# Will this change to a Trainium2 kernel pass its check?

The kernel runs 4 model parts in a row (deberta, fastc, griffin, zamba) on the 8 cores of one Trainium2 chip. It is written with Tile and Bass and kept as a source tree under src/, which a build step joins into one file. The check builds it, runs it in the instruction-level simulator with the race detector on, and compares the outputs with a reference. The source before the change passes.

## The change

~~~diff
--- a/src/fastc/plan.py
+++ b/src/fastc/plan.py
@@ -33,7 +33,8 @@
 ]
 PREPARED = "vrows1 fropein frope4 cols1 rope rot"
 FIRST_PART = "y0 fx fnorm fhT fhid fraw ft1 ft2 f_qT f_diag f_rows cols1 rope rot"
-MAIN = "fx ftmp fnorm fhT fhid f_qT fu fu2 fsig fmix fmixT wide_g wide_b f_p0 f_p1 f_pt0 f_pt1 y1 f_keys f_values f_diag f_rows edge cols1"
+ATTENTION = "fx f_qT fmix fmixT wide_g wide_b f_p0 f_p1 f_pt0 f_pt1 f_keys f_values f_rows cols1"
+REST = "fx ftmp fnorm fhT fhid fu fu2 fsig wide_g wide_b y1 f_diag f_rows edge cols1"
 def row(k, name):
     i = ROWS.index(name)
     at = 32 * (i % 3)
--- a/src/griffin/config.py
+++ b/src/griffin/config.py
@@ -8,7 +8,7 @@
 FF = 384
 EPS = 1e-6
 FIRST = 24
-WUY, WRI, WO, GATE, UP, DOWN = 0, 1, 2, 3, 4, 5
+WUY, WRI, GU, UD = 0, 1, 2, 3
 PART = 96
 COLS = dict(g_a=0, g_m=8, b_y=16, b_u=17, rate=18, b_r=19, b_i=20, b_o=21, b_yb=22, b_ub=23, rateb=24, b_rb=25, b_ib=26, taps=27, tapsb=31)
 
--- a/src/griffin/gates.py
+++ b/src/griffin/gates.py
@@ -1,6 +1,7 @@
 from concourse import mybir
-from src.griffin.config import A, B, FIRST, KC, N, WRI
+from src.griffin.config import A, B, KC, N, WRI
 from src.griffin.load import constant
+from src.griffin.plan import part
 ALU = mybir.AluOpType
 ACT = mybir.ActivationFunctionType
 SIZES = (A, B)
@@ -9,10 +10,8 @@
 def gates(k, n, ws):
     p, a, v, g = n
     nc = k.nc
-    slot = ws.slots[(FIRST + WRI) % len(ws.slots)]
-    part = lambda at, n: slot[:, at : at + KC * n].rearrange("p (c n) -> p c n", n=n)
     for j, (at, width) in enumerate(((2 * KC * A, 2 * B), (0, A), (KC * A, A))):
-        w = part(at, width)
+        w = part(ws, WRI, at, KC, width)
         for c in range(KC):
             mm = nc.tensor.matmul(k.bank(j)[0:width, :], lhsT=w[:, c, :], rhs=block(k, "u", c), start=c == 0, stop=c == KC - 1)
         mm.then_inc(k.pe, 1)
--- a/src/griffin/load.py
+++ b/src/griffin/load.py
@@ -1,6 +1,7 @@
 from concourse import mybir
 from src.common.vectors import by128
-from src.griffin.config import A, B, CH, COLS, FF, FIRST, GATE, TAPS, UP, WUY
+from src.griffin.config import A, B, CH, COLS, TAPS, WUY
+from src.griffin.plan import gate, part, up
 ALU = mybir.AluOpType
 ACT = mybir.ActivationFunctionType
 def rows(k):
@@ -38,9 +39,7 @@
             k.nc.vector.tensor_scalar(out=k[name][0:size, j, :], in0=k["ident"][0:size, 0:size], scalar1=k["cols2"][0:size, c : c + 1], scalar2=None, op0=ALU.mult).then_inc(k.dve, 1)
     return p, a, v + 8, g
 def in_views(ws):
-    slot = ws.slots[(FIRST + WUY) % len(ws.slots)]
-    part = lambda at, n: slot[:, at : at + 8 * n].rearrange("p (c n) -> p c n", n=n)
-    return part(0, A), part(8 * A, A), part(16 * A, 2 * B)
+    return part(ws, WUY, 0, 8, A), part(ws, WUY, 8 * A, 8, A), part(ws, WUY, 16 * A, 8, 2 * B)
 def fold_in(k, n, ws):
     p, a, v, g = n
     nc = k.nc
@@ -55,10 +54,9 @@
     return p, a, v + 24, g
 def fold_mlp(k, n, ws):
     p, a, v, g = n
-    for i in (GATE, UP):
-        w = ws.view(FIRST + i, 8, FF)
-        for c in range(8):
-            gain = k["cols2"][:, COLS["g_m"] + c : COLS["g_m"] + c + 1]
-            k.nc.vector.tensor_scalar(out=w[:, c, :], in0=w[:, c, :], scalar1=gain, scalar2=None, op0=ALU.mult).then_inc(k.dve, 1)
+    for c in range(8):
+        gain = k["cols2"][:, COLS["g_m"] + c : COLS["g_m"] + c + 1]
+        for w in (gate(ws, c), up(ws, c)):
+            k.nc.vector.tensor_scalar(out=w, in0=w, scalar1=gain, scalar2=None, op0=ALU.mult).then_inc(k.dve, 1)
     return p, a, v + 16, g
 
--- a/src/griffin/mlp.py
+++ b/src/griffin/mlp.py
@@ -1,14 +1,14 @@
 from concourse import mybir
-from src.griffin.config import D, DOWN, FF, FIRST, GATE, N, UP
+from src.griffin.config import D, FF, UD
+from src.griffin.plan import gate, part, up
 ALU = mybir.AluOpType
 ACT = mybir.ActivationFunctionType
 def hidden(k, n, m, ws, done):
     p, a, v, g = n
     nc, at, rs = k.nc, 2 * m, k["g_rs"][:]
-    for j, load in enumerate((GATE, UP)):
-        w = ws.view(FIRST + load, 8, FF)
+    for j, w in enumerate((gate, up)):
         for c in range(8):
-            mm = nc.tensor.matmul(k.bank(at + j), lhsT=w[:, c, m * 128 : m * 128 + 128], rhs=k["g_x2"][:, c, :], start=c == 0, stop=c == 7)
+            mm = nc.tensor.matmul(k.bank(at + j), lhsT=w(ws, c)[:, m * 128 : m * 128 + 128], rhs=k["g_x2"][:, c, :], start=c == 0, stop=c == 7)
         mm.then_inc(k.pe, 1)
     if m == 0:
         nc.tensor.matmul(k.bank(7), lhsT=k["ones32"][0:8, :], rhs=k["g_ss8"][:], start=True, stop=True).then_inc(k.pe, 1)
@@ -31,7 +31,7 @@
     return p + (3 if m == 0 else 2), a + 1, v + 3, g
 def down(k, n, ws, done):
     p, a, v, g = n
-    nc, w, ps = k.nc, ws.view(FIRST + DOWN, 24, 128), k.bank(6)
+    nc, w, ps = k.nc, part(ws, UD, 4 * FF, 24, 128), k.bank(6)
     for m in range(3):
         for r in range(8):
             mm = nc.tensor.matmul(ps, lhsT=w[:, 3 * r + m, :], rhs=k[f"g_hid{m}"][:, r, :], start=m == r == 0, stop=m == 2 and r == 7)
--- a/src/griffin/outproj.py
+++ b/src/griffin/outproj.py
@@ -1,11 +1,12 @@
 from concourse import mybir
-from src.griffin.config import COLS, FIRST, KC, N, WO
+from src.griffin.config import COLS, KC, N, WUY
 from src.griffin.gates import block
+from src.griffin.plan import AT_O, part
 ALU = mybir.AluOpType
 ACT = mybir.ActivationFunctionType
 def project(k, n, ws, done):
     p, a, v, g = n
-    nc, w, ps = k.nc, ws.view(FIRST + WO, KC, 128), k.bank(6)
+    nc, w, ps = k.nc, part(ws, WUY, AT_O, KC, 128), k.bank(6)
     for c in (8, 9, *range(8)):
         mm = nc.tensor.matmul(ps, lhsT=w[:, c, :], rhs=block(k, "s", c), start=c == 8, stop=c == 7)
     mm.then_inc(k.pe, 1)
--- a/src/griffin/plan.py
+++ b/src/griffin/plan.py
@@ -1,5 +1,5 @@
 from src.common.arena import BF, F32, GA, GB, LAST, WORK
-from src.griffin.config import A, B, CH, FF, KC, N, PART, TAPS
+from src.griffin.config import A, B, CH, FF, FIRST, GU, KC, N, PART, TAPS, UD
 def place(k):
     k.place_all(GA, [("g_h", (128, 8, 4, PART), BF), ("g_sa", (128, 8, N), BF), ("g_sb", (128, 2, N), BF), ("g_x1", (128, 8, PART), BF)])
     k.place_all(GB, [("g_ua", (128, 8, N), BF), ("g_ub", (128, 2, N), BF)])
@@ -44,7 +44,14 @@
     r, i = w("r"), w("i")
     at = 2 * KC * A
     out += [channel_rows(0, r[:, 0:A], A) + channel_rows(KC * A, i[:, 0:A], A) + channel_rows(at, r[:, A:CH], 2 * B) + channel_rows(at + B, i[:, A:CH], 2 * B)]
-    out += [channel_rows(0, w("o"), 128)]
-    out += [[("", 0, FF, w("mgate"))], [("", 0, FF, w("mup"))], [("", 0, 128, w("mdown"))]]
+    out[0] += channel_rows(AT_O, w("o"), 128)
+    out += [[("", 0, FF, w("mgate")), ("", 8 * FF, FF, w("mup")[0:512, :])], [("", 0, FF, w("mup")[512:1024, :]), ("", 4 * FF, 128, w("mdown"))]]
     return out
+AT_O = 16 * A + 16 * B
+def part(ws, load, at, blocks, width):
+    return ws.slots[(FIRST + load) % len(ws.slots)][:, at : at + blocks * width].rearrange("p (c n) -> p c n", n=width)
+def gate(ws, c):
+    return part(ws, GU, 0, 8, FF)[:, c, :]
+def up(ws, c):
+    return part(ws, GU, 8 * FF, 4, FF)[:, c, :] if c < 4 else part(ws, UD, 0, 4, FF)[:, c - 4, :]
 
--- a/src/schedule.py
+++ b/src/schedule.py
@@ -99,99 +99,101 @@
         ws.load(27, loads[3], done)
         n = f_ffn.normed(k, n, 6, True, "a")
         n = f_qkv.qkv(k, n, ws, done)
-        nc.sync.wait_ge(k.pe, n[0])
-        ws.load(28, loads[4], done)
         n = turn_rows(k, n, k["vrows2"], k["cols2"], 7)
         n = g_load.constants(k, n)
         close(k, done, n, f_plan.FIRST_PART + " vrows2 cols2 g_c ident twice ones half stat w5 banks0 banks1 banks2 banks3")
     receive(k, y0, hold=True)
-    k.nc.scalar.dma_start(out=k.outs[0][:, :], in_=k["y0all"][:, :])
     gather(k, k["f_keys"][:], k["f_keys_own"][:].rearrange("p m t -> p (m t)"), "R p f -> S p R f")
     gather(k, k["f_values"][:], k["f_values_own"][0:96, :], "R (c i) f -> S (R i) c f", c=6)
-    with section(k, "f_main") as done:
-        k.nc.gpsimd.memset(k["fu2"][:], 0.0).then_inc(k.pool, 1)
-        n = f_attention.attend(k, (0, 0, 0, 1), ws)
-        z_loads = z_plan.loads(k)
-        nc.sync.wait_ge(k.pe, n[0])
-        ws.load(29, loads[5], done)
-        n = f_ffn.normed(k, n, 0, False, "c")
+    z_loads = z_plan.loads(k)
+    with section(k, "f_attention") as done:
+        n = f_attention.attend(k, (0, 0, 0, 0), ws)
+        nc.sync.wait_ge(k.scored, 13)
+        ws.load(28, z_loads[0], done)
+        nc.sync.wait_ge(k.pe, n[0])
+        ws.load(29, z_loads[1], done)
+        close(k, done, n, f_plan.ATTENTION + " ident ones stat banks0 banks1 banks2 banks3")
+    nc.sync.dma_start(out=k.outs[0][:, :], in_=k["y0all"][:, :])
+    with section(k, "f_rest") as done:
+        nc.gpsimd.memset(k["fu2"][:], 0.0).then_inc(k.pool, 1)
+        n = f_ffn.normed(k, (0, 0, 0, 1), 0, False, "c")
         n = f_conv.gated(k, n, ws)
         nc.sync.wait_ge(k.pe, n[0])
-        ws.load(30, z_loads[0], done)
+        ws.load(30, z_loads[2], done)
         n = f_conv.convolve(k, n, ws)
         nc.sync.wait_ge(k.pe, n[0])
-        ws.load(31, z_loads[1], done)
+        ws.load(31, z_loads[3], done)
         n = f_ffn.normed(k, n, 1, False, "f2")
         n = f_ffn.half_step(k, n, 40, ws, "f2", F2UP, F2DOWN, k["fx"])
         n = g_load.fold_in(k, n, ws)
         n = g_load.diagonals(k, n)
         n = g_load.fold_mlp(k, n, ws)
-        for i in range(2):
-            nc.sync.wait_ge(k.upped, 48 + 8 * i)
-            ws.load(32 + i, z_loads[2 + i], done)
-        nc.sync.wait_ge(k.pe, n[0])
-        for i in range(2):
-            ws.load(34 + i, z_loads[4 + i], done)
         n = f_finish.finish(k, n)
         n = g_handover.prepare(k, n, done)
-        close(k, done, n, f_plan.MAIN + " g_diaga g_diagb cols2 ident twice ones half stat w0 w3 w4 banks0 banks1 banks2 banks3")
+        names = " g_diaga g_diagb cols2 ident twice ones half stat w0 w2 w3 w8 w9 w10 w11 banks0 banks1 banks2 banks3"
+        close(k, done, n, f_plan.REST + names)
     gather(k, k["g_h"][:], k["g_hs"][:], "R p c t -> S p R c t")
     scatter(k, k["g_x1"][:], k["g_xs"][:], "R p S t -> S p R t")
 def griffin(k, ws):
     with section(k, "g_in") as done:
         n = g_inproj.branches(k, (0, 0, 0, 0), ws, done)
-        k.nc.sync.wait_ge(k.pe, n[0])
-        ws.load(36, z_plan.loads(k)[6], done)
         n = z_fold.fold_in(k, n, ws, (*z_fold.PG, *z_fold.U[0:2]))
-        close(k, done, n, "g_h g_upa g_upb g_diaga g_diagb g_sidea g_sideb cols2 g_c half w6 w7 w8 banks0 banks1 banks2")
+        close(k, done, n, "g_h g_upa g_upb g_diaga g_diagb g_sidea g_sideb cols2 g_c half w0 w4 w5 w6 banks0 banks1 banks2")
     gather(k, k["g_ub"][:], k["g_ucb"][0:32, :], "R (b i) t -> S (R i) b t", b=2)
     receive(k, send(k, k["g_ua"][:], k["g_uca"][:], "R p t -> S p R t"), hold=True)
     gather(k, k["y1all"][:, :], k["y1"][4:100, :], "R p f -> S (R p) f")
-    k.nc.scalar.dma_start(out=k.outs[1][:, :], in_=k["y1all"][:, :])
+    k.nc.sync.dma_start(out=k.outs[1][:, :], in_=k["y1all"][:, :])
     with section(k, "g_recur") as done:
         n = g_gates.gates(k, (0, 0, 0, 0), ws)
+        k.nc.sync.wait_ge(k.pe, 1)
+        z_loads = z_plan.loads(k)
+        for i in (32, 33):
+            ws.load(i, z_loads[i - 28], done)
         n = g_gates.recur(k, n, done)
         n = z_load.constants(k, n)
-        n = z_fold.fold_in(k, n, ws, (*z_fold.U[2:], *z_fold.Z[0:1]))
+        n = z_fold.fold_in(k, n, ws, z_fold.U[2:])
         names = " ".join(f"g_{x}{t}" for x in ("u", "uc", "keep", "ti", "root", "trail", "side") for t in "ab")
-        close(k, done, n, names + " w1 g_c z_heads z_headf z_eps z_skip z_tri z_diag ident cols2 w7 w8 w9 w10 banks0 banks1")
+        close(k, done, n, names + " w1 g_c z_heads z_headf z_eps z_skip z_tri z_diag ident cols2 w5 w6 banks0 banks1")
     gather(k, k["g_sb"][:], k["g_gsb"][0:32, :], "R (b i) t -> S (R i) b t", b=2)
     gather(k, k["g_sa"][:], k["g_gsa"][:], "R p t -> S p R t")
     with section(k, "g_out") as done:
         n = g_outproj.project(k, (0, 0, 0, 0), ws, done)
-        close(k, done, n, "g_sa g_sb g_x1 g_x2T g_sq g_c cols2 ones ones32 w2 banks3")
+        close(k, done, n, "g_sa g_sb g_x1 g_x2T g_sq g_c cols2 ones ones32 w0 banks3")
     gather(k, k["g_x2"][:], k["g_x2b"][:], "R p t -> S p R t")
     gather(k, k["g_ss8"][:], k["g_ssrow"][:], "R p t -> S (R p) t")
     for m in range(3):
         with section(k, f"g_hidden{m}") as done:
             n = g_mlp.hidden(k, (0, 0, 0, 0), m, ws, done)
-            more = (" g_ss8 ones32 g_c banks3", "", " z_wdt w9 w10 cols2")[m]
+            if m == 0:
+                k.nc.sync.wait_ge(k.pe, 1)
+                ws.load(34, z_loads[6], done)
+            more = (" g_ss8 ones32 g_c banks3", "", " z_wdt w7 w8 cols2")[m]
             if m == 2:
-                n = z_fold.fold_in(k, n, ws, (*z_fold.Z[1:], *z_fold.DT))
-            close(k, done, n, f"g_x2 g_rs g_gate g_gel w3 w4 banks{m}" + more)
+                n = z_fold.fold_in(k, n, ws, (*z_fold.Z, *z_fold.DT))
+            close(k, done, n, f"g_x2 g_rs g_gate g_gel w2 w3 banks{m}" + more)
         gather(k, k[f"g_hid{m}"][:], k[f"g_hid{m}own"][:], "R p t -> S p R t")
     with section(k, "g_down") as done:
         n = g_mlp.down(k, (0, 0, 0, 0), ws, done)
-        close(k, done, n, "g_hid0 g_hid1 g_hid2 g_x2T y2T g_c ones32 ident w5 banks2 banks3")
-    gather(k, k["z_x"][:], k["y2T"][:, 0:256], "R p t -> S p R t")
+        close(k, done, n, "g_hid0 g_hid1 g_hid2 g_x2T y2T g_c ones32 ident w3 banks2 banks3")
+    receive(k, send(k, k["z_x"][:], k["y2T"][:, 0:256], "R p t -> S p R t"), hold=True)
     return send(k, k["y2all"][:, :], k["y2rows"][:], "R p j f -> S (j p) (R f)")
 def zamba(k, ws, y2):
     with section(k, "z_mix") as done:
         n = z_inproj.project(k, (0, 0, 0, 0), ws)
         n = z_ssd.mix(k, n, done)
         names = "z_x z_sq z_rs z_gate z_tmp z_up z_val z_put z_get z_link z_fade z_m z_ssown z_s z_diag z_tri z_skip z_headf z_eps z_wdt ones"
-        close(k, done, n, names + " w6 w7 w9 banks0 banks1 banks2 banks3")
+        close(k, done, n, names + " w4 w5 w7 banks0 banks1 banks2 banks3")
     for i in range(2):
         gather(k, k[f"z_v{i}"][:], k[f"z_own{i}"][:], "R p h t -> S p R h t")
     gather(k, k["z_ss"][:], k["z_ssown"][:], "R p i -> S p R i")
     receive(k, y2)
-    mine = k["y2all"][0:256, bass.ds((k.pid_act % 4) * 256, 256)].rearrange("(j p) n -> p j n", p=128)
-    k.nc.scalar.dma_start(out=k["z_res"][:], in_=mine)
-    k.nc.scalar.dma_start(out=k.outs[2][:, :], in_=k["y2all"][:, :])
+    mine = k["y2all"][0:256, bass.ds((k.pid_sp % 4) * 256, 256)].rearrange("(j p) n -> p j n", p=128)
+    k.nc.sync.dma_start(out=k["z_res"][:], in_=mine)
+    k.nc.sync.dma_start(out=k.outs[2][:, :], in_=k["y2all"][:, :])
     with section(k, "z_out") as done:
         n = z_fold.fold_out(k, (0, 0, 0, 0), ws)
         n = z_outproj.project(k, n, ws)
-        close(k, done, n, "z_v0 z_v1 z_ss z_s z_res y3 half cols2 w11 w0 banks0 banks1")
+        close(k, done, n, "z_v0 z_v1 z_ss z_s z_res y3 half cols2 w9 w10 banks0 banks1")
     gather(k, k["y3all"][:], k["y3"][:], "R p j n -> S p R j n")
     out = k.outs[3].rearrange("(j p) (r n) -> p r j n", p=128, n=256)
     for j in range(2):
--- a/src/zamba/config.py
+++ b/src/zamba/config.py
@@ -7,7 +7,7 @@
 TAPS = 4
 OWN = 256
 EPS = 1e-5
-FIRST = 30
+FIRST = 28
 WPG, WU, WZ, WO = 0, 1, 3, 5
 TILES = 6
 COLS = dict(g_a=35, g_o=51, taps=83, put=99, get=103)
~~~

## Review

The diff moves six weight loads into four, renumbers ring slots, splits section f_main into f_attention and f_rest, and adds a wait on k.scored at 13. This look, taken from the src/schedule.py hunk, asks which semaphores, section and close helpers, and earlier loads surround the changed lines.

~~~text
$ cat -n src/schedule.py | sed -n '40,119p'
40	    d_plan.place(k)
41	    f_plan.place(k)
42	    g_plan.place(k)
43	    z_plan.place(k)
44	    for i in range(3):
45	        k.t[f"y{i}all"] = k.nc.dram_tensor(f"y{i}all", list(outs[i].shape), BF)
46	    stack.enter_context(tc.manual_schedule())
47	    with exchange.open_exchange(k, [k[n] for n in (*LANDING, "y0all", "y1all", "y2all")]):
48	        y0 = deberta(k, ws)
49	        fastc(k, ws, y0)
50	        y2 = griffin(k, ws)
51	        zamba(k, ws, y2)
52	def deberta(k, ws):
53	    nc, loads = k.nc, d_plan.loads(k.ins)
54	    with section(k, "d_keys") as done:
55	        ws.load(0, loads[0], done)
56	        ws.load(1, loads[1], done)
57	        k.pid_act, k.pid_sp = nc.scalar.partition_id(), nc.sync.partition_id()
58	        d_load.load_rows(k, done)
59	        d_load.load_bias(k, 0)
60	        done[(k.got[4], 48)] = [k["pos0"][:]]
61	        ws.load(2, loads[2], done)
62	        n = build_consts(k)
63	        n = d_qkv.turn_x(k, n)
64	        n = d_qkv.keys(k, n, ws, done)
65	        n = d_qkv.queries(k, n, ws)
66	        n = d_qkv.values(k, n, ws, done)
67	        f_load.load_small(k, done)
68	        close(k, done, n, "ident twice rev ones ones32 half cols0 stat x16 xT qT vrows vrows2 w0 w1 w2 banks0 banks1 banks2 banks3")
69	    gather(k, k["keys"][:], k["keys_own"][:].rearrange("p m t -> p (m t)"), "R p f -> S p R f")
70	    gather(k, k["values"][:], k["values_own"][0:96, :], "R (c i) f -> S (R i) c f", c=6)
71	    with section(k, "d_main") as done:
72	        nc.sync.wait_ge(k.scored, 1)
73	        for j in range(1, 4):
74	            d_load.load_bias(k, j)
75	        for i in range(3, 12):
76	            ws.load(i, loads[i], done)
77	        load_rows(k, k["vrows2"], g_load.rows(k) + z_load.rows(k), k.got[3])
78	        z_load.load_small(k, k.got[3])
79	        done[(k.got[3], 16 * 27)] = [k["vrows2"][:], k["z_wdt"][:], k["z_heads"][:]]
80	        n = d_attention.attend(k, (0, 0, 0, 0))
81	        n = d_ffn.project(k, n, ws)
82	        f_plan.load_behind_deberta(k, ws, done, n)
83	        n = d_ffn.normed(k, n)
84	        n = f_load.turn_small(k, n)
85	        n = d_ffn.ffn(k, n, ws)
86	        close(k, done, n, d_plan.MAIN + " " + f_plan.PREPARED + " ident rev ones half cols0 stat banks0 banks1 banks2 banks3")
87	    return send(k, k["y0all"][:, :], k["y0"][4:100, :], "R p f -> S (R p) f")
88	def fastc(k, ws, y0):
89	    with section(k, "f_first") as done:
90	        nc, loads = k.nc, g_plan.loads(k.ins)
91	        n = f_ffn.first_norm(k, (0, 0, 0, 0))
92	        n = f_ffn.half_step(k, n, 24, ws, "f1", F1UP, F1DOWN, k["y0"])
93	        n = f_load.diagonals(k, n)
94	        for i in range(2):
95	            nc.sync.wait_ge(k.upped, 32 + 8 * i)
96	            ws.load(24 + i, loads[i], done)
97	        nc.sync.wait_ge(k.pe, n[0])
98	        ws.load(26, loads[2], done)
99	        ws.load(27, loads[3], done)
100	        n = f_ffn.normed(k, n, 6, True, "a")
101	        n = f_qkv.qkv(k, n, ws, done)
102	        nc.sync.wait_ge(k.pe, n[0])
103	        ws.load(28, loads[4], done)
104	        n = turn_rows(k, n, k["vrows2"], k["cols2"], 7)
105	        n = g_load.constants(k, n)
106	        close(k, done, n, f_plan.FIRST_PART + " vrows2 cols2 g_c ident twice ones half stat w5 banks0 banks1 banks2 banks3")
107	    receive(k, y0, hold=True)
108	    k.nc.scalar.dma_start(out=k.outs[0][:, :], in_=k["y0all"][:, :])
109	    gather(k, k["f_keys"][:], k["f_keys_own"][:].rearrange("p m t -> p (m t)"), "R p f -> S p R f")
110	    gather(k, k["f_values"][:], k["f_values_own"][0:96, :], "R (c i) f -> S (R i) c f", c=6)
111	    with section(k, "f_main") as done:
112	        k.nc.gpsimd.memset(k["fu2"][:], 0.0).then_inc(k.pool, 1)
113	        n = f_attention.attend(k, (0, 0, 0, 1), ws)
114	        z_loads = z_plan.loads(k)
115	        nc.sync.wait_ge(k.pe, n[0])
116	        ws.load(29, loads[5], done)
117	        n = f_ffn.normed(k, n, 0, False, "c")
118	        n = f_conv.gated(k, n, ws)
119	        nc.sync.wait_ge(k.pe, n[0])
~~~

Lines 94-103 of src/schedule.py load 24 to 28 behind k.upped and k.pe, and line 113 shows attention. The lines did not show where ws or section is made. This look asks where ws.load, the slots and the semaphores scored and upped are defined, raised and awaited across src.

~~~text
$ grep -rnE 'def load\(|slots|k\.scored|k\.upped|\.slot\(|"scored"|"upped"|scored|upped|def (section|close|view|send|receive|gather)\b|\.view\(|class ' src
src/griffin/gates.py:12:    slot = ws.slots[(FIRST + WRI) % len(ws.slots)]
src/griffin/gates.py:25:    def view(x, tile):
src/griffin/mlp.py:9:        w = ws.view(FIRST + load, 8, FF)
src/griffin/mlp.py:34:    nc, w, ps = k.nc, ws.view(FIRST + DOWN, 24, 128), k.bank(6)
src/griffin/outproj.py:8:    nc, w, ps = k.nc, ws.view(FIRST + WO, KC, 128), k.bank(6)
src/griffin/load.py:41:    slot = ws.slots[(FIRST + WUY) % len(ws.slots)]
src/griffin/load.py:59:        w = ws.view(FIRST + i, 8, FF)
src/deberta/ffn.py:9:    w = ws.view(FIRST + WO, C, D)
src/deberta/ffn.py:27:        return ws.view(FIRST + UP + h // C, C, D)[:, :, h % C * 128 : h % C * 128 + 128]
src/deberta/ffn.py:31:        return ws.view(FIRST + DOWN + h // C, C, D)[:, h % C, :]
src/deberta/qkv.py:38:    for half, ps in enumerate(by_feature(k, ws.view(FIRST + WK, C, D), EDGE, OWN, 0)):
src/deberta/qkv.py:47:    nc, w = k.nc, ws.view(FIRST + WV, C, D)
src/deberta/qkv.py:64:    for half, ps in enumerate(by_feature(k, ws.view(FIRST + WQ, C, D), 0, T, 4)):
src/schedule.py:72:        nc.sync.wait_ge(k.scored, 1)
src/schedule.py:95:            nc.sync.wait_ge(k.upped, 32 + 8 * i)
src/schedule.py:130:            nc.sync.wait_ge(k.upped, 48 + 8 * i)
src/common/section.py:3:def section(k, name):
src/common/section.py:7:def close(k, done, n, names):
src/common/arena.py:14:class Kit:
src/common/arena.py:22:        for name in ("scored", "topped", "exped", "turned", "copied0", "copied1", "mixed", "upped", "acted"):
src/common/stream.py:2:class Stream:
src/common/stream.py:6:        self.slots = [k.place(f"w{i}", (128, SLOT // 2), BF, RING + SLOT * i) for i in range(SLOTS)]
src/common/stream.py:7:    def view(self, i, chunks, width):
src/common/stream.py:8:        return self.slots[i % SLOTS][:, 0 : chunks * width].rearrange("p (c n) -> p c n", n=width)
src/common/stream.py:9:    def load(self, i, parts, done, before=0):
src/common/stream.py:10:        nc, sem, slot, count = self.k.nc, self.sem[i % SLOTS], self.slots[i % SLOTS], before
src/common/mlp.py:12:        mm.then_inc(k.upped, 1)
src/common/mlp.py:13:        nc.scalar.wait_ge(k.upped, b + h + 1)
src/common/exchange.py:12:def send(k, dst, src, pattern, **sizes):
src/common/exchange.py:15:def receive(k, ticket, hold=False):
src/common/exchange.py:18:def gather(k, dst, src, pattern, **sizes):
src/common/heads.py:17:        mm.then_inc(k.scored, 1)
src/common/heads.py:20:        nc.vector.wait_ge(k.scored, q + h + 1)
src/build.py:43:class Module:
src/build.py:112:            self.edit(n.lineno, line.index(n.name.encode(), line.index(b"class " if isinstance(n, ast.ClassDef) else b"def ", n.col_offset) + 4), n.name, self.prefix + n.name)
src/build.py:158:def load(name):
src/fastc/plan.py:58:        nc.sync.wait_ge(k.upped, 6 * j + 6)
src/fastc/conv.py:9:    nc, w, at = k.nc, ws.view(FIRST + PW1, C, 1024), COLS["b_pw1"]
src/fastc/conv.py:52:    w = ws.view(FIRST + PW2, C, D)
src/fastc/attention.py:20:    w = ws.view(FIRST + VO, 2 * C, D)
(49 lines in all)
~~~

The grep places slots, view and load in src/common/stream.py lines 5 to 10, scored in src/common/heads.py lines 17 and 20, and a load helper using upped in src/fastc/plan.py line 58. This look, from those Stream lines, asks how many slots the ring has, which semaphore each load counts, and where a load part's column offset goes.

~~~text
$ cat -n src/common/stream.py | sed -n '1,30p'
1	from src.common.arena import BF, RING, SLOT, SLOTS
2	class Stream:
3	    def __init__(self, k):
4	        self.k = k
5	        self.sem = [k.tc.alloc_semaphore(f"weights{i}") for i in range(SLOTS)]
6	        self.slots = [k.place(f"w{i}", (128, SLOT // 2), BF, RING + SLOT * i) for i in range(SLOTS)]
7	    def view(self, i, chunks, width):
8	        return self.slots[i % SLOTS][:, 0 : chunks * width].rearrange("p (c n) -> p c n", n=width)
9	    def load(self, i, parts, done, before=0):
10	        nc, sem, slot, count = self.k.nc, self.sem[i % SLOTS], self.slots[i % SLOTS], before
11	        for kind, at, pitch, src in parts:
12	            if kind == "b":
13	                pieces = [(slot[:, at : at + src.shape[2]], src)]
14	            else:
15	                src = src.rearrange("c p n -> p c n") if kind == "a" else src.rearrange("(c p) n -> p c n", p=128)
16	                start = at // pitch * pitch
17	                dst = slot[:, start : start + src.shape[1] * pitch].rearrange("p (c n) -> p c n", n=pitch)
18	                pieces = [(dst[:, :, at - start : at - start + src.shape[2]], src)]
19	            for out, piece in pieces:
20	                nc.sync.dma_start(out=out, in_=piece).then_inc(sem, 16)
21	                count += 16
22	        done.pop((sem, before), None)
23	        done[(sem, count)] = [slot[:]]
24	        return count
~~~

The grep places a wait on k.upped in src/fastc/plan.py line 58, the file whose MAIN list the change splits into ATTENTION and REST. This look, from that line and the first hunk of the diff, asks which tiles MAIN named, where they lie, and which loads are issued in that file with what waits.

~~~text
$ cat -n src/fastc/plan.py | sed -n '1,66p'
1	from src.common.arena import BF, F32, GB, LAST, WORK
2	from src.fastc.config import BLOCKS, C, D, FF, FIRST, OWN, ROWS, T, TAPS
3	def place(k):
4	    k.place_all(LAST + 2560, [("rope", (128, 4, T), F32), ("rot", (128, 128), BF), ("fropein", (128, 2, 32), BF), ("frope4", (128, 2, 4, 32), BF)])
5	    k.place("f_rows", (128, 2, D), BF, LAST + 5248)
6	    k.place_all(GB, [("f_keys", (128, 8, C * OWN), BF), ("f_values", (128, BLOCKS, D), BF), ("f_diag", (128, TAPS * C, 128), BF)])
7	    end = k.place_all(WORK, OWN_TENSORS)
8	    assert end <= LAST, end - WORK
9	OWN_TENSORS = [
10	    ("fx", (128, D), BF),
11	    ("ftmp", (128, D), F32),
12	    ("fnorm", (128, D), BF),
13	    ("fhT", (128, C, T), BF),
14	    ("fhid", (128, FF // 128, T), BF),
15	    ("fraw", (128, 2, C, T), BF),
16	    ("ft1", (128, C, T), F32),
17	    ("ft2", (128, C, T), F32),
18	    ("f_qT", (128, C, T), BF),
19	    ("f_keys_own", (128, C, OWN), BF),
20	    ("f_values_own", (128, D), BF),
21	    ("fu", (128, C, T), BF),
22	    ("fu2", (128, C, T), BF),
23	    ("fsig", (128, C, T), F32),
24	    ("fmix", (128, D), BF),
25	    ("fmixT", (128, C, T), BF),
26	    ("wide_g", (128, D), F32),
27	    ("wide_b", (128, D), F32),
28	    ("f_p0", (128, 768), BF),
29	    ("f_p1", (128, 768), BF),
30	    ("f_pt0", (128, BLOCKS, T), BF),
31	    ("f_pt1", (128, BLOCKS, T), BF),
32	    ("y1", (128, D), BF),
33	]
34	PREPARED = "vrows1 fropein frope4 cols1 rope rot"
35	FIRST_PART = "y0 fx fnorm fhT fhid fraw ft1 ft2 f_qT f_diag f_rows cols1 rope rot"
36	MAIN = "fx ftmp fnorm fhT fhid f_qT fu fu2 fsig fmix fmixT wide_g wide_b f_p0 f_p1 f_pt0 f_pt1 y1 f_keys f_values f_diag f_rows edge cols1"
37	def row(k, name):
38	    i = ROWS.index(name)
39	    at = 32 * (i % 3)
40	    return k["f_rows"][at : at + 1, i // 3, :]
41	def loads(ins):
42	    w = lambda n: ins["fastc_w_" + n]
43	    n = C * D
44	    out = [[("", 0, 1024, w("f1up")[:, 1024 * j : 1024 * j + 1024])] for j in range(2)]
45	    out += [[("", 0, D, w("f1down")[1024 * j : 1024 * j + 1024, :])] for j in range(2)]
46	    out += [[("", 0, D, w("q")[:, :]), ("", n, D, w("k")[:, :])], [("", 0, D, w("v")[:, :]), ("", n, D, w("o")[:, :])]]
47	    out += [[("", 0, 1024, w("pw1")[:, :])], [("", 0, D, w("pw2")[:, :])]]
48	    out += [[("", 0, 1024, w("f2up")[:, 1024 * j : 1024 * j + 1024])] for j in range(2)]
49	    out += [[("", 0, D, w("f2down")[1024 * j : 1024 * j + 1024, :])] for j in range(2)]
50	    return out
51	def load_behind_deberta(k, ws, done, n):
52	    nc, parts = k.nc, loads(k.ins)
53	    for i in range(3):
54	        ws.load(FIRST + i, parts[i], done)
55	    nc.sync.wait_ge(k.pe, n[0])
56	    ws.load(FIRST + 3, parts[3], done, 16)
57	    for j in range(4):
58	        nc.sync.wait_ge(k.upped, 6 * j + 6)
59	        ws.load(FIRST + 4 + j, parts[4 + j], done, 16)
60	    nc.sync.wait_ge(k.pe, n[0] + 5)
61	    for j in range(4):
62	        ws.load(FIRST + 8 + j, parts[8 + j], done, 16)
~~~

The ring lines show that view and load wrap modulo SLOTS and that load records the slot in done; src/fastc/plan.py lines 46 and 51 to 62 put q and k weights in fastc load 4. Load 28 leaves f_first, whose close names w5 and not w4. This look, from the close definition, asks what names and done each impose on a section.

~~~text
$ cat -n src/common/section.py | sed -n '1,40p'
1	from contextlib import contextmanager
2	@contextmanager
3	def section(k, name):
4	    done = {}
5	    with k.tc.tile_critical(name=name, done=done):
6	        yield done
7	def close(k, done, n, names):
8	    tensors = [k[name] for name in names.split()]
9	    for sem, count in zip((k.pe, k.act, k.dve, k.pool), n):
10	        if count:
11	            done.setdefault((sem, count), []).extend(t[:] for t in tensors)
~~~

The same lines leave open which ring slots fastc attention reads and which counts it raises; the new wait on k.scored at 13 stands after attend. This look, from the call f_attention.attend in the diff, asks how many scored and pe increments attend makes and where it reads the view printed at its line 20.

~~~text
$ cat -n src/fastc/attention.py | sed -n '1,50p'
1	from src.common import heads, norm
2	from src.deberta.config import H as BEFORE
3	from src.fastc.config import C, COLS, D, FIRST, H, T, VO
4	from src.fastc.plan import row
5	def attend(k, n, ws):
6	    bias = k["cols1"][:, COLS["b_v"] : COLS["b_v"] + C]
7	    pair = lambda name: (k[name + "0"], k[name + "1"])
8	    counts = [n]
9	    def between(h):
10	        if h == 5:
11	            counts.append(heads.scale(k, counts[-1], BEFORE, H, 0, k["fmix"], T))
12	        if h == 6:
13	            counts.append(heads.turn_back(k, counts[-1], H, 0, k["fmix"], k["fmixT"], k["ident"], bias, T))
14	    heads.attend(k, BEFORE, H, k["f_keys"], k["f_values"], k["f_qT"], pair("f_p"), pair("f_pt"), None, None, T, between)
15	    norm.begin_rows(k, k.bank(0)[0:T, :], k["fx"][0:T, :], row(k, "b_o"), k["ident"])
16	    n = norm.spread(k, counts[-1], k["wide_g"][0:T, :], row(k, "g_out"), 2)
17	    n = norm.spread(k, n, k["wide_b"][0:T, :], row(k, "b_out"), 3)
18	    n = heads.scale(k, n, BEFORE, H, 1, k["fmix"], T)
19	    p, a, v, g = n = heads.turn_back(k, n, H, 1, k["fmix"], k["fmixT"], k["ident"], bias, T)
20	    w = ws.view(FIRST + VO, 2 * C, D)
21	    k.nc.tensor.wait_ge(k.dve, v)
22	    for c in range(C):
23	        mm = k.nc.tensor.matmul(k.bank(0)[0:T, :], lhsT=k["fmixT"][:, c, :], rhs=w[:, C + c, :], start=False, stop=c == C - 1)
24	    mm.then_inc(k.pe, 1)
25	    return p + 1, a, v, g
~~~

close ties each named tile to the section's final counts through done; attention reads the VO view at line 20, and scored is counted from BEFORE, so lines did not show whether 13 is the first fastc head. Since w4 drops out of f_first, this look asks where the library defines tile_critical and what its done mapping must cover.

~~~text
$ grep -rnE 'tile_critical|done\b.*(dict|tensor|sem)|not in done|manual_schedule' lib/concourse
(library or docs, not printed)
~~~

The grep places the definition at lib/concourse/tile_rust.pyi line 849, with done at line 854, but those lines did not show what done covers. This look, from that pointer, asks what a section waits for on entry and what a later access of an unlisted tile waits for.

~~~text
$ cat -n lib/concourse/tile_rust.pyi | sed -n '846,925p'
(library or docs, not printed)
~~~

Those stub lines gave only the signature: what done covers stays unshown. Hazards named: w4 read in f_first without a done entry before load 28, scored at 13 met early, slots too small for 4608 columns, the moved SP copies blocking, and renumbered zamba slots. This look asks what docs say of done and unlisted tensors.

~~~text
$ grep -rnE 'done=|`done`|done\[|not (named|listed|covered) (in|by)' docs
(library or docs, not printed)
~~~

The constants behind two of these hazards were not in the lines so far: src/common/stream.py line 1 imports SLOT and SLOTS, and src/fastc/attention.py line 2 imports H as BEFORE. This look, from those imports, asks their values, together with A, B, KC, FF, FIRST and the zamba slot names and uses.

~~~text
$ grep -rnE '^(RING|SLOT|SLOTS|GA|GB|LAST|WORK|H|A|B|KC|FF|C|D|N|FIRST|QK|VO|PW1|PW2|F2UP|F2DOWN|[A-Z, 0-9]*(SLOT|WORK|LAST|PW1|QK)[A-Z, 0-9]*|[A-Z, ]*\bH\b[A-Z, ]*|[A-Z, ]*\bA\b[A-Z, ]*) *=|^(PG|U|Z|DT|WO) = |ws\.view\(FIRST|W(PG|U|Z|O)\b.*=' src
src/griffin/config.py:1:N = 512
src/griffin/config.py:2:D = 1024
src/griffin/config.py:3:A = 128
src/griffin/config.py:4:B = 32
src/griffin/config.py:6:KC = 10
src/griffin/config.py:8:FF = 384
src/griffin/config.py:10:FIRST = 24
src/griffin/config.py:11:WUY, WRI, WO, GATE, UP, DOWN = 0, 1, 2, 3, 4, 5
src/griffin/mlp.py:9:        w = ws.view(FIRST + load, 8, FF)
src/griffin/mlp.py:34:    nc, w, ps = k.nc, ws.view(FIRST + DOWN, 24, 128), k.bank(6)
src/griffin/outproj.py:8:    nc, w, ps = k.nc, ws.view(FIRST + WO, KC, 128), k.bank(6)
src/griffin/load.py:59:        w = ws.view(FIRST + i, 8, FF)
src/deberta/config.py:1:D = 768
src/deberta/config.py:2:H = 12
src/deberta/config.py:7:C = D // 128
src/deberta/config.py:8:FF = 3072
src/deberta/config.py:10:FIRST = 0
src/deberta/config.py:11:WK, WQ, WV, WO, UP, DOWN = 0, 1, 2, 3, 4, 8
src/deberta/ffn.py:9:    w = ws.view(FIRST + WO, C, D)
src/deberta/ffn.py:27:        return ws.view(FIRST + UP + h // C, C, D)[:, :, h % C * 128 : h % C * 128 + 128]
src/deberta/ffn.py:31:        return ws.view(FIRST + DOWN + h // C, C, D)[:, h % C, :]
src/deberta/qkv.py:38:    for half, ps in enumerate(by_feature(k, ws.view(FIRST + WK, C, D), EDGE, OWN, 0)):
src/deberta/qkv.py:47:    nc, w = k.nc, ws.view(FIRST + WV, C, D)
src/deberta/qkv.py:64:    for half, ps in enumerate(by_feature(k, ws.view(FIRST + WQ, C, D), 0, T, 4)):
src/common/arena.py:5:SLOT = 9216
src/common/arena.py:6:SLOTS = 12
src/common/arena.py:7:RING = 0
src/common/arena.py:9:GA = CONST + 4096
src/common/arena.py:10:GB = GA + 24576
src/common/arena.py:11:WORK = GB + 24576
src/common/arena.py:12:LAST = WORK + 41312
src/common/heads.py:5:N = 96
src/common/heads.py:6:B = 6
src/fastc/config.py:1:D = 512
src/fastc/config.py:2:H = 8
src/fastc/config.py:7:C = D // 128
src/fastc/config.py:8:FF = 2048
src/fastc/config.py:11:FIRST = 12
src/fastc/config.py:12:F1UP, F1DOWN, QK, VO, PW1, PW2, F2UP, F2DOWN = 0, 2, 4, 5, 6, 7, 8, 10
src/fastc/conv.py:9:    nc, w, at = k.nc, ws.view(FIRST + PW1, C, 1024), COLS["b_pw1"]
(56 lines in all)
~~~

The docs grep pointed to docs/trainium-docs/programming-models/02-tile.md lines 135 to 160, on entry waits and tensors left out of done; constants give SLOT 9216 bytes, 12 slots and deberta H 12, so 13 is the first fastc head. This look asks what follows for w4, left out of f_first.

~~~text
$ cat -n docs/trainium-docs/programming-models/02-tile.md | sed -n '130,180p'
(library or docs, not printed)
~~~

The docs lines answer it: an access to a hand-placed tensor left out of done waits for all earlier work, and the drains stay. Open remain the z_fold pieces against renumbered slots and receive with hold on z_x. This look, from the z_fold and receive hunks, asks what lines define both.

~~~text
$ grep -rnE '\bhold\b|\bticket\b|WPG|\bWU\b|\bWZ\b|^(U|Z|DT|PG)\b|^PG|\bDT\b|TILES|FIRST \+ [a-z(]|ws\.slots\[|def fold_|def channel_rows|def place\(|alloc_sbuf_tensor_at' src
src/griffin/gates.py:12:    slot = ws.slots[(FIRST + WRI) % len(ws.slots)]
src/griffin/mlp.py:9:        w = ws.view(FIRST + load, 8, FF)
src/griffin/plan.py:3:def place(k):
src/griffin/plan.py:37:def channel_rows(at, w, pitch):
src/griffin/load.py:41:    slot = ws.slots[(FIRST + WUY) % len(ws.slots)]
src/griffin/load.py:44:def fold_in(k, n, ws):
src/griffin/load.py:56:def fold_mlp(k, n, ws):
src/griffin/load.py:59:        w = ws.view(FIRST + i, 8, FF)
src/deberta/plan.py:3:def place(k):
src/schedule.py:107:    receive(k, y0, hold=True)
src/schedule.py:148:    receive(k, send(k, k["g_ua"][:], k["g_uca"][:], "R p t -> S p R t"), hold=True)
src/schedule.py:170:                n = z_fold.fold_in(k, n, ws, (*z_fold.Z[1:], *z_fold.DT))
src/common/arena.py:25:    def place(self, name, shape, dtype, offset):
src/common/arena.py:31:        self.t[name] = self.nc.alloc_sbuf_tensor_at(name, list(shape), dtype, offset=self.base + offset)
src/common/exchange.py:15:def receive(k, ticket, hold=False):
src/common/exchange.py:16:    sem, n, dst = ticket
src/common/exchange.py:17:    k.cc.wait_inc(sem, n, acquire=[dst], block_collective=hold)
src/build.py:181:    def place(name):
src/fastc/plan.py:3:def place(k):
src/fastc/plan.py:54:        ws.load(FIRST + i, parts[i], done)
src/fastc/ffn.py:26:    w_up = lambda h: ws.view(FIRST + up + h // 8, C, 1024)[:, :, h % 8 * 128 : h % 8 * 128 + 128]
src/fastc/ffn.py:27:    w_down = lambda h: ws.view(FIRST + down + h // 8, 8, D)[:, h % 8, :]
src/zamba/config.py:11:WPG, WU, WZ, WO = 0, 1, 3, 5
src/zamba/config.py:12:TILES = 6
src/zamba/inproj.py:2:from src.zamba.config import CH, F, FIRST, H, N, TAPS, TILES, WPG, WU, WZ
src/zamba/inproj.py:9:            lhsT = ws.view(FIRST + WPG, 32, 128)[:, 16 * m + c, :]
src/zamba/inproj.py:11:            lhsT = ws.view(FIRST + (WU if m < TILES else WZ), 8, CH)[:, c, (m - 2) % 4 * 128 : (m - 2) % 4 * 128 + 128]
src/zamba/inproj.py:42:    at = (m + 4) % TILES
src/zamba/plan.py:3:from src.zamba.config import CH, E, H, N, OWN, TAPS, TILES
src/zamba/plan.py:4:def place(k):
src/zamba/plan.py:8:    k.place("z_diag", (128, TAPS * TILES, 128), BF, GA + 17920)
src/zamba/plan.py:18:    ("z_up", (128, TILES, N + 4), BF),
src/zamba/fold.py:2:from src.zamba.config import CH, COLS, FIRST, OWN, WO, WPG, WU, WZ
src/zamba/fold.py:5:PG, U, Z, DT = range(0, 16), range(16, 24), range(24, 32), range(32, 40)
src/zamba/fold.py:8:        w, at = ws.view(FIRST + WPG, 32, 128), 16 * (step // 8)
src/zamba/fold.py:10:    if step in DT:
src/zamba/fold.py:12:    load, c = (WU, step - 16) if step in U else (WZ, step - 24)
src/zamba/fold.py:13:    return ws.view(FIRST + load, 8, CH)[:, c, :], ws.view(FIRST + load + 1, 8, CH)[:, c, :], c
src/zamba/fold.py:14:def fold_in(k, n, ws, steps):
src/zamba/fold.py:25:def fold_out(k, n, ws):
(42 lines in all)
~~~

The last lines answer both: src/zamba/fold.py lines 5 to 13 put U in ring loads WU and WU+1 and Z in WZ and WZ+1, matching the new close names, and src/common/exchange.py line 17 passes hold as block_collective. The zamba tile placements and the bodies of heads.attend and qkv were not read. This asks whether the changed kernel passes.

## Verdict

1. The change packs six griffin loads into 24 to 27, renumbers zamba loads to 28 to 34, splits f_main, moves output copies to SP and holds z_x.
2. Capacity: SLOT 9216 bytes is 4608 bfloat16 columns. GU fills 12*384 = 4608, UD 4*384 + 24*128 = 4608, and o ends at 2560 + 10*128 = 3840. The starts 3072, 1536 and 2560 are multiples of their pitches (stream.py 16-18). Closed.
3. Slot 4 held fastc q and k. Load 28 stood in f_first behind k.pe; now it waits for scored 13. Deberta H is 12 and heads.py waits q+h+1, so 13 is likely the first fastc head, behind qkv on PE. If w4 is missing from done in f_first, the docs say drains stay and its next access waits for all earlier work.
4. Slot 5 holds VO, read at attention.py 20-23; load 29 waits for attend's final pe count. Closed.
5. Zamba slots: PG w4, U w5 w6, Z w7 w8, output w9 w10. The closes of g_in, g_recur, g_hidden2 and z_out name them. Slots 8 to 11 held F2UP and F2DOWN, and f_rest lists them. Closed.
6. SP copies and the z_x hold wait on earlier sends; a cycle is unlikely, but exchange's sending side is unread, so open.
7. Zamba tiles placed over ring slots 4 or 5: unread, open. The scored wait weighs most and comes out ordered.

Forecast: passes.

## The check

~~~text
tile_stack_deberta_fastc_griffin_zamba.py: 40 modules, 1806 lines
Relative error of output 0 in the simulator: 3.781e-03
Relative error of output 1 in the simulator: 5.708e-03
Relative error of output 2 in the simulator: 8.512e-03
Relative error of output 3 in the simulator: 9.633e-03
1 passed
~~~

## What the pass rests on

The kernel passed with four relative errors of at most 9.633e-03. The load into slot 5 behind attend's last matmul looks like the order without a second guard, since src/fastc/attention.py lines 20 to 23 read VO at the end of attend. This look asks for the exact lines of section f_attention and its waits in the changed source.

~~~text
$ cat -n src/schedule.py | sed -n '88,122p'
88	def fastc(k, ws, y0):
89	    with section(k, "f_first") as done:
90	        nc, loads = k.nc, g_plan.loads(k.ins)
91	        n = f_ffn.first_norm(k, (0, 0, 0, 0))
92	        n = f_ffn.half_step(k, n, 24, ws, "f1", F1UP, F1DOWN, k["y0"])
93	        n = f_load.diagonals(k, n)
94	        for i in range(2):
95	            nc.sync.wait_ge(k.upped, 32 + 8 * i)
96	            ws.load(24 + i, loads[i], done)
97	        nc.sync.wait_ge(k.pe, n[0])
98	        ws.load(26, loads[2], done)
99	        ws.load(27, loads[3], done)
100	        n = f_ffn.normed(k, n, 6, True, "a")
101	        n = f_qkv.qkv(k, n, ws, done)
102	        n = turn_rows(k, n, k["vrows2"], k["cols2"], 7)
103	        n = g_load.constants(k, n)
104	        close(k, done, n, f_plan.FIRST_PART + " vrows2 cols2 g_c ident twice ones half stat w5 banks0 banks1 banks2 banks3")
105	    receive(k, y0, hold=True)
106	    gather(k, k["f_keys"][:], k["f_keys_own"][:].rearrange("p m t -> p (m t)"), "R p f -> S p R f")
107	    gather(k, k["f_values"][:], k["f_values_own"][0:96, :], "R (c i) f -> S (R i) c f", c=6)
108	    z_loads = z_plan.loads(k)
109	    with section(k, "f_attention") as done:
110	        n = f_attention.attend(k, (0, 0, 0, 0), ws)
111	        nc.sync.wait_ge(k.scored, 13)
112	        ws.load(28, z_loads[0], done)
113	        nc.sync.wait_ge(k.pe, n[0])
114	        ws.load(29, z_loads[1], done)
115	        close(k, done, n, f_plan.ATTENTION + " ident ones stat banks0 banks1 banks2 banks3")
116	    nc.sync.dma_start(out=k.outs[0][:, :], in_=k["y0all"][:, :])
117	    with section(k, "f_rest") as done:
118	        nc.gpsimd.memset(k["fu2"][:], 0.0).then_inc(k.pool, 1)
119	        n = f_ffn.normed(k, (0, 0, 0, 1), 0, False, "c")
120	        n = f_conv.gated(k, n, ws)
121	        nc.sync.wait_ge(k.pe, n[0])
122	        ws.load(30, z_loads[2], done)
~~~

The pass left open where the scored counts come from, since the grep printed single lines of src/common/heads.py. This look, from those lines 17 and 20, asks in which order attend raises scored and whether the first head's score stands well ahead of the matmuls at src/fastc/attention.py lines 22 to 24 on the tensor engine.

~~~text
$ cat -n src/common/heads.py | sed -n '1,60p'
1	from concourse import mybir
2	ALU = mybir.AluOpType
3	ACT = mybir.ActivationFunctionType
4	E = 64
5	N = 96
6	B = 6
7	def attend(k, q, heads, keys, values, qT, p, pt, neg, pos, T, between):
8	    nc, st = k.nc, k["stat"]
9	    per = heads // 2
10	    psum = lambda h: k.ps[h % 2][0:T, :].rearrange("p (r x) -> p r x", x=128)[:, :, 0:N]
11	    turned = lambda h: k.bank16(4 + h % 2)[:, 0 : B * T].rearrange("p (c t) -> p c t", t=T)
12	    def score(h):
13	        m, at = h // 2, E * (h % 2)
14	        for half in range(2):
15	            r = slice(4 * half, 4 * half + 4)
16	            mm = nc.tensor.matmul(psum(h)[:, r, :], lhsT=qT[at : at + E, m, :], rhs=keys[at : at + E, r, m * N : m * N + N], start=True, stop=True)
17	        mm.then_inc(k.scored, 1)
18	    def maximum(h):
19	        top = st[0:T, h : h + 1]
20	        nc.vector.wait_ge(k.scored, q + h + 1)
21	        if pos is None:
22	            op = nc.vector.tensor_reduce(out=top, in_=psum(h), axis=mybir.AxisListType.XY, op=ALU.max, negate=True)
23	        else:
24	            by_core = lambda ap: ap.rearrange("p (r x) -> p r x", x=N)
25	            op = nc.vector.tensor_tensor_reduce(
26	                out=by_core(neg[h % 2][0:T, :]), in0=psum(h), in1=by_core(pos(h)), scale=-1.0, scalar=3e38, op0=ALU.add, op1=ALU.min, accum_out=top
27	            )
28	        op.then_inc(k.topped, 1)
29	    def exponential(h):
30	        blocks = lambda ap: ap.rearrange("p r (c i) -> p r c i", i=16)
31	        src = psum(h) if pos is None else neg[h % 2][0:T, :].rearrange("p (r x) -> p r x", x=N)
32	        out = p[h % 2][0:T, :].rearrange("p (c r i) -> p r c i", c=B, r=8)
33	        nc.scalar.wait_ge(k.topped, q + h + 1)
34	        nc.scalar.activation(
35	            out=out, in_=blocks(src), func=ACT.Exp, bias=st[0:T, h : h + 1], scale=1.0 if pos is None else -1.0, accum_out=st[0:T, 16 + h : 17 + h]
36	        ).then_inc(k.exped, 1)
37	    def turn(h):
38	        nc.tensor.wait_ge(k.exped, q + h + 1)
39	        for c in range(B):
40	            mm = nc.tensor.transpose(turned(h)[:, c, :], p[h % 2][0:T, c * 128 : c * 128 + 128], k["ident"][0:T, 0:T])
41	        mm.then_inc(k.turned, 1)
42	    def mix(h):
43	        out = k.bank(6 + h // per)[0:T, (h % per) * E : (h % per) * E + E]
44	        nc.tensor.wait_ge((k.copied0, k.copied1)[h % 2], q // 2 + h // 2 + 1)
45	        for c in range(B):
46	            mm = nc.tensor.matmul(out, lhsT=pt[h % 2][:, c, :], rhs=values[:, c, h * E : h * E + E], start=c == 0, stop=c == B - 1)
47	        mm.then_inc(k.mixed, 1)
48	    score(0)
49	    score(1)
50	    maximum(0)
51	    maximum(1)
52	    exponential(0)
53	    for h in range(heads):
54	        turn(h)
55	        if h + 2 < heads:
56	            score(h + 2)
57	        if h:
58	            mix(h - 1)
59	        if h % 2 == 0:
60	            nc.vector.wait_ge(k.turned, q + h + 1)
~~~

The earlier lines did not show whether fastc's qkv itself adds slot 4 to done. This look, from the call f_qkv.qkv with done in src/schedule.py, asks which views that file reads and which done keys it sets.

~~~text
$ grep -rnE 'done|ws\.|^def |wait_ge|QK|VO' src/fastc/qkv.py
2:from src.fastc.config import C, COLS, D, EDGE, FIRST, OWN, QK, T, VO
4:def project(k, w, bank):
11:def rotate(k, i, ps, out, lo, width, projected, rotated, v):
15:    nc.vector.wait_ge(k.pe, projected)
17:    nc.tensor.wait_ge(k.dve, v + 1)
23:    nc.vector.wait_ge(k.dve, v + 1)
25:    nc.vector.wait_ge(k.pe, rotated)
27:    nc.vector.wait_ge(k.dve, v + 3)
29:def qkv(k, n, ws, done):
31:    nc, wq, w = k.nc, ws.view(FIRST + QK, 2 * C, D), ws.view(FIRST + VO, 2 * C, D)
32:    nc.tensor.wait_ge(k.dve, v)
33:    nc.tensor.wait_ge(k.act, a)
39:    nc.scalar.wait_ge(k.pe, p + 2)
44:    done[(k.dve, v + 4)] = [k["f_keys_own"][:]]
45:    done[(k.act, a + 1)] = [k["f_values_own"][:]]
~~~

The qkv lines show done keys for f_keys_own and f_values_own, so slot 4 has no entry there; src/common/heads.py lines 48 to 56 show scored rising on PE long before the VO matmuls. src/schedule.py line 113 stands between those matmuls and load 29. This asks what the check reports with line 113 taken away.

src/schedule.py line 113 makes SP wait for attend's final k.pe count before load 29 writes zamba weights over slot 5, which src/fastc/attention.py lines 20 to 23 read as VO in the last matmuls. Tile adds no wait between instructions of one section body. Without line 113 the scored wait at line 111 lets the DMA start after the first head's score matmuls, while PE has still to run the matmuls of src/fastc/attention.py lines 22 to 24, which read w5. The race detector should then report a race on w5 between the DMA write and the matmul read.

~~~diff
--- a/src/schedule.py
+++ b/src/schedule.py
@@ -110,7 +110,6 @@
         n = f_attention.attend(k, (0, 0, 0, 0), ws)
         nc.sync.wait_ge(k.scored, 13)
         ws.load(28, z_loads[0], done)
-        nc.sync.wait_ge(k.pe, n[0])
         ws.load(29, z_loads[1], done)
         close(k, done, n, f_plan.ATTENTION + " ident ones stat banks0 banks1 banks2 banks3")
     nc.sync.dma_start(out=k.outs[0][:, :], in_=k["y0all"][:, :])
~~~

data race: the race detector likely reports RaceCondition on w5 between the SP load 29 and the PE matmul of attention.py line 23, in section f_attention, on one or more of the workers.

~~~text
tile_stack_deberta_fastc_griffin_zamba.py: 40 modules, 1805 lines
E   concourse.bass_interp.WorkerRaceCondition: Worker process crashed during simulation: 1 (exit code 1), 2 (exit code 1), 3 (exit code 1), 4 (exit code 1), 5 (exit code 1), 6 (exit code 1), 7 (exit code 1), 8 (exit code 1)
E   Worker 1 raised bass_rust.RaceCondition: Single-core race (core 0)
E   READ(timed_kernel/w5_109) without proper synchronization with prior op WRITE(timed_kernel/w5_109) that updates weights5 to 64, but this READ only waited on weights5 >= 48. The prior op is SDMA packets on HWDGE queue of SP (qSPDynamicHW) engines 0,1,2,3,4,5,6,7,8,9,10,11,12,13,14,15 (#90 on engine 0).
E   Prior Instruction I-1794 :  SP DMACopy wait:S[DMAHOSTGEN1_88]>=16 out=[dt.bfloat16@timed_kernel/w5_109_set:[[4608, 128], [512, 8], [1, 512]], R64[SP_bcreg0_lo:SP_bcreg0_hi]] in=[dt.bfloat16@zamba_w_u_set:R[SP_tmp_4035][[4608, 128], [589824, 8], [1, 512]], R64[SP_bcreg0_lo:SP_bcreg0_hi]] queue=qSPDynamicHW mode=Copy oob_is_err=True cce_op=AluOpType.bypass single_packet=False ant_dge_precooked=True  update:S[weights5]+=16 layer=timed_kernel
E   Current Instruction I-1787 :  PE Matmult wait:S[count_dve]>=118 out=[dt.float32@banks0_set:[[1024, 104], [1, 512]]] in=[dt.bfloat16@timed_kernel/w5_109_set+2048:[[4608, 128], [1, 512]], dt.bfloat16@timed_kernel/fmixT_172_set:[[416, 128], [1, 104]]] start_tensor_calc=False stop_tensor_calc=False tile_size=(128, 128) tile_position=(0, 0)  layer=timed_kernel
E   Prior WRITE AP: PhysicalAccessPattern(ap=[[4608, 128], [512, 8], [1, 512]], offset=0, dtype=dt.bfloat16, dynamic_ap_info=None, memref='timed_kernel/w5_109', memsetref='timed_kernel/w5_109_set', shape_register=None, bass_ap=None)
E   Current READ AP: PhysicalAccessPattern(ap=[[4608, 128], [1, 512]], offset=2048, dtype=dt.bfloat16, dynamic_ap_info=None, memref='timed_kernel/w5_109', memsetref='timed_kernel/w5_109_set', shape_register=None, bass_ap=None)
E   Shadow view of prior WRITE:1195
E   Shadow view of current READ:1253
E   Prior Instruction Traceback:
E     File "test_sim_stack_deberta_fastc_griffin_zamba.py", line 1161, in test_tile_stack_deberta_fastc_griffin_zamba
E       _rtest()
E     File "test_sim_stack_deberta_fastc_griffin_zamba.py", line 867, in test_tile_stack_deberta_fastc_griffin_zamba
E       _ret = tile_stack_deberta_fastc_griffin_zamba_kernel(tc, ins, outs)
E     File "src/main.py:11, in tile_stack_deberta_fastc_griffin_zamba_kernel
E       schedule__run(tc, ins, outs, stack)
E     File "src/schedule.py:49, in schedule__run
E       schedule__fastc(k, ws, y0)
E     File "src/schedule.py:113, in schedule__fastc
E       ws.load(29, z_loads[1], done)
E     File "src/common/stream.py:20, in load
E       nc.sync.dma_start(out=out, in_=piece).then_inc(sem, 16)
E   Current Instruction Traceback:
E     File "test_sim_stack_deberta_fastc_griffin_zamba.py", line 1161, in test_tile_stack_deberta_fastc_griffin_zamba
E       _rtest()
E     File "test_sim_stack_deberta_fastc_griffin_zamba.py", line 867, in test_tile_stack_deberta_fastc_griffin_zamba
E       _ret = tile_stack_deberta_fastc_griffin_zamba_kernel(tc, ins, outs)
E     File "src/main.py:11, in tile_stack_deberta_fastc_griffin_zamba_kernel
E       schedule__run(tc, ins, outs, stack)
E     File "src/schedule.py:49, in schedule__run
E       schedule__fastc(k, ws, y0)
E     File "src/schedule.py:110, in schedule__fastc
E       n = fastc_attention__attend(k, (0, 0, 0, 0), ws)
E     File "src/fastc/attention.py:23, in fastc_attention__attend
E       mm = k.nc.tensor.matmul(k.bank(0)[0:fastc_config__T, :], lhsT=k["fmixT"][:, c, :], rhs=w[:, fastc_config__C + c, :], start=False, stop=c == fastc_config__C - 1)
E   caused by RuntimeError: in instruction I-1787: OpDebugInfo(OpDebugInfoData { op_name: None, tensorizer_id: None, filename: Some("tile_stack_deberta_fastc_griffin_zamba.py"), lineno: Some(728), bass_funcname: Some("fastc_attention__attend"), kernel_name: Some("test_tile_stack_deberta_fastc_griffin_zamba:timed_kernel"), 
E   (The other workers' errors are in this exception's `raised`, and on stderr.)
1 failed
~~~

## Why

In src/schedule.py, section f_attention issues load 29 into ring slot w5 after SP has waited for the k.pe count that attend returns. That count includes the increment on the last matmul of src/fastc/attention.py, lines 22 to 24, which reads VO from w5. With only that wait taken away, worker 1 raised RaceCondition: the matmul of line 23 read w5 without synchronization with the SP DMA write of load 29. With the wait in place, the changed kernel passed. The runs do not isolate the k.scored wait before load 28, the repacked griffin weights, the renumbered zamba slots, the moved output copies or the held z_x receive. In these runs, load 29 into w5 held behind attend's final k.pe count, as it also stood in the source before the change, and raced when that wait was gone.

Read before the verdict: src/schedule.py:40-119, src/common/stream.py:1-30, src/fastc/plan.py:1-66, src/common/section.py:1-40, src/fastc/attention.py:1-50, lib/concourse/tile_rust.pyi:846-925, docs/trainium-docs/programming-models/02-tile.md:130-180.
